# Will this change to a Trainium2 kernel pass its check?

The kernel runs 3 model parts in a row (fnetb, mingru, cerebras) on the 8 cores of one Trainium2 chip. It is written with Tile and Bass and kept as a source tree under src/, which a build step joins into one file. The check builds it, runs it in the instruction-level simulator with the race detector on, and compares the outputs with a reference. The source before the change passes.

## The change

~~~diff
--- a/src/common/core.py
+++ b/src/common/core.py
@@ -21,6 +21,7 @@
         self.listed += self.table + self.stream.landed
         self.together = [self.first, self.small, self.late, *self.table]
         self.free = {}
+        self.marks = {}
         self.evacuated = [[] for _ in range(8)]
         self.kept = 0
         self.held = {}
--- a/src/common/stream.py
+++ b/src/common/stream.py
@@ -1,6 +1,6 @@
 from src.common.arena import REGION
 from src.common.tick import Tick, wait, waits
-UNIT, UNITS, SEMS, DEPTH = 1536, REGION["ring"][1] // 1536, 24, 5
+UNIT, UNITS, SEMS, DEPTH = 1536, REGION["ring"][1] // 1536, 24, 6
 class Load:
     def __init__(self, name, source, shape, units, at):
         self.name, self.source, self.shape, self.units, self.at = name, source, shape, units, at
@@ -12,7 +12,7 @@
         self.flying = []
     def list(self, rows):
         for row in rows:
-            if len(row) == 5:
+            if len(row) != 4:
                 self.rows.append(row)
                 continue
             name, source, shape, units = row
@@ -27,7 +27,11 @@
         c = self.core
         for _ in range(min(most, len(self.rows) - self.next)):
             row = self.rows[self.next]
-            if isinstance(row, tuple):
+            if isinstance(row, tuple) and len(row) == 1:
+                if row[0] not in c.marks:
+                    return
+                wait(c.SP, *c.marks[row[0]])
+            elif isinstance(row, tuple):
                 if row[4] not in c.free:
                     return
                 self.hold()
--- a/src/plan.py
+++ b/src/plan.py
@@ -13,9 +13,11 @@
     ins, values = core.ins, core.mem["values"]
     keys = lambda first, last: cerebras.keys(ins, first, last)
     early, later = (lambda a, b: cerebras.values(ins, values, a, b, "values, first half")), (lambda a, b: cerebras.values(ins, values, a, b, "values, second half"))
-    gates = mingru.gates(ins)
-    rows = fnetb.tables(ins) + fnetb.up(ins) + keys(0, 2) + fnetb.down(ins) + keys(2, 8) + gates[:4] + early(0, 8)
-    rows += gates[4:] + mingru.sides(ins) + mingru.up(ins) + mingru.down(ins) + keys(8, 16) + later(8, 16)
-    rows += cerebras.heads(ins) + cerebras.dense(ins)
+    up, down, sides, gated, heads = fnetb.up(ins), fnetb.down(ins), mingru.sides(ins), mingru.up(ins), cerebras.heads(ins)
+    rows = fnetb.tables(ins) + up[:2] + keys(0, 2) + [("pair0",)] + up[2:] + down[:3] + [("shared0",)]
+    rows += down[3:] + keys(2, 7) + [("pair1",)] + keys(7, 8) + mingru.gates(ins) + sides[:3] + [("shared1",)]
+    rows += sides[3:] + early(0, 8) + gated[:2] + [("ends",)] + keys(8, 14) + gated[2:3] + [("pair2",)]
+    rows += gated[3:] + mingru.down(ins) + [("shared2",)] + keys(14, 16) + later(8, 16) + [("pair3",)]
+    rows += heads[:3] + [("rows",)] + heads[3:] + cerebras.dense(ins)
     core.stream.list(rows)
 
--- a/src/schedule.py
+++ b/src/schedule.py
@@ -16,19 +16,17 @@
     plan.stream(c)
     c.turned, c.keys = [], Keys(c)
     gathers = [c.nc.dram_tensor(f"gather{i}", [1024, 768], BF) for i in (0, 1)]
-    with c.section("up to attention"):
+    for e in range(4):
+        c.marks[f"pair{e}"], c.marks[f"shared{e}"] = (c.links.pair[e], 16), (c.links.shared[e], 16)
+    c.marks["ends"] = (c.links.ends, 16)
+    with c.section("all layers"):
         fnet_layer(c)
         gates_part(c, gathers[0])
         gated_part(c)
         attention(c, hand_over(c), gathers[1])
-    stores.store(c, outs[0][:, :], gathers[0][:, :])
-    stores.store(c, outs[1][:, :], gathers[1][:, :])
-    with c.section("output and mlp"):
-        last.load(c)
-        output.exchange(c, output.project(c))
-        c.stream.pump()
-        dense.down(c, dense.up(c, widen.flip(c, widen.normalize(c))))
-        last.finish(c)
+        dense_part(c)
+    for out, gathered in zip(outs, gathers):
+        stores.store(c, out[:, :], gathered[:, :])
     stores.store(c, outs[2][:, :], c.mem["all_y"][:].rearrange("p r d -> p (r d)"))
 def fnet_layer(c):
     tables.load(c)
@@ -94,19 +92,20 @@
     sided = sides.end(c, mem["xt1"], begun)
     carry.exchange(c, joined)
     c.stream.pump()
-    c.keys.flip("aaaaaaaa")
-    counts = trail.trail(c, carry.combine(c, carry.receive(c)), sided)
-    c.keys.flip("aaaa")
+    received = carry.receive(c)
+    c.stream.pump()
+    c.keys.flip("aaaaaa")
+    counts = trail.trail(c, carry.combine(c, received), sided)
     c.stream.pump()
     product = lambda s: out.product(c, s, "go", 6, lambda f: (c.dve, counts[s, f]), "out_bias")
     sums.send(c, 2, product(1))
     product(0)
 def gated_part(c):
     mem = c.mem
-    c.keys.flip("aaa")
+    c.keys.flip("aaaaaa")
     summed = sums.receive(c, 2)
     c.stream.pump()
-    c.keys.flip("aaaa")
+    c.keys.flip("aaaaaa")
     ready = turn_over(c, 2, summed, mingru.EPS, False, mem["xt0"], mingru.MLP_GAIN, keep=mem["keep"])
     counts = gated.up(c, mem["xt0"], ready)
     c.stream.pump()
@@ -120,6 +119,7 @@
     wait(c.POOL, c.dve, d)
     keep = c.mem["keep"]
     v = c.links.fan_out(c.links.rows, c.mem["row_in"][:], lambda r: keep[64 * (r % 2) : 64 * (r % 2) + 64, :])
+    c.marks["rows"] = (c.pool, v)
     c.sliced = c.links.fan_out(c.links.slices, c.mem["x_slice"][:], lambda r: keep[:, 192 * (r % 4) : 192 * (r % 4) + 192])
     c.holds(c.pool, *c.names("keep", "row_in", "x_slice"))
     return v
@@ -145,10 +145,10 @@
     mixed = mix.cached(c, weights.columns(c, d, a))
     preload.preload(c, F.Gelu_apprx_tanh)
     mix.exchange(c, mixed)
-    first_used_later(c)
-def first_used_later(c):
-    tensors = c.names("x_sent", "x_own", "all_x", "end_bias", "wide_rows", "h2_t", "hidden3", "partial", "parts", "y_own", "all_y")
-    c.POOL.clobber_nop([c.POOL.lower_ap(t[:]) for t in tensors])
-    c.pool.by(c.POOL.nop())
-    c.holds(c.pool, *tensors)
+def dense_part(c):
+    last.load(c)
+    output.exchange(c, output.project(c))
+    c.stream.pump()
+    dense.down(c, dense.up(c, widen.flip(c, widen.normalize(c))))
+    last.finish(c)
 
~~~

## Review

The diff raises DEPTH from 5 to 6, adds one-element rows that make SP wait on c.marks, and returns from the loop when a mark is absent. This look at the whole of src/common/stream.py asks how DEPTH, SEMS, hold and the ring units order a load against the readers of the bytes it overwrites.

~~~text
$ cat -n src/common/stream.py | sed -n '1,80p'
1	from src.common.arena import REGION
2	from src.common.tick import Tick, wait, waits
3	UNIT, UNITS, SEMS, DEPTH = 1536, REGION["ring"][1] // 1536, 24, 5
4	class Load:
5	    def __init__(self, name, source, shape, units, at):
6	        self.name, self.source, self.shape, self.units, self.at = name, source, shape, units, at
7	        self.tensor, self.landed, self.ready, self.freed = None, None, 0, None
8	class Stream:
9	    def __init__(self, core):
10	        self.core, self.landed = core, [Tick(core.tc, f"load{i}") for i in range(SEMS)]
11	        self.rows, self.loads, self.by_name, self.next, self.head, self.issued = [], [], {}, 0, 0, 0
12	        self.flying = []
13	    def list(self, rows):
14	        for row in rows:
15	            if len(row) == 5:
16	                self.rows.append(row)
17	                continue
18	            name, source, shape, units = row
19	            if self.head % UNITS + units > UNITS:
20	                self.head += UNITS - self.head % UNITS
21	            load = Load(name, source, shape, units, self.head)
22	            self.head += units
23	            self.rows.append(load)
24	            self.loads.append(load)
25	            self.by_name[name] = load
26	    def pump(self, most=99):
27	        c = self.core
28	        for _ in range(min(most, len(self.rows) - self.next)):
29	            row = self.rows[self.next]
30	            if isinstance(row, tuple):
31	                if row[4] not in c.free:
32	                    return
33	                self.hold()
34	                waits(c.SP, c.free[row[4]])
35	                tick = c.cached[len(self.flying) % len(c.cached)]
36	                self.flying.append((tick, tick.by(c.SP.dma_start(out=row[3], in_=row[1]), 16)))
37	                c.holds(tick, row[2])
38	            elif not self.ring_load(row):
39	                return
40	            self.next += 1
41	    def hold(self):
42	        if len(self.flying) >= DEPTH:
43	            wait(self.core.SP, *self.flying[-DEPTH])
44	    def ring_load(self, load):
45	        c, i = self.core, self.issued
46	        over = [x for x in self.loads[:i] if x.at < load.at + load.units - UNITS and x.at + x.units > load.at - UNITS]
47	        if i >= SEMS:
48	            over.append(self.loads[i - SEMS])
49	        if any(x.freed is None for x in over):
50	            return False
51	        self.hold()
52	        load.tensor = c.mem.place(load.name, "ring", load.at % UNITS * UNIT, load.shape)
53	        for x in over:
54	            wait(c.SP, c.pe, x.freed)
55	        load.landed = self.landed[i % SEMS]
56	        load.ready = load.landed.by(c.SP.dma_start(out=load.tensor[:], in_=load.source), 16)
57	        self.flying.append((load.landed, load.ready))
58	        c.holds(load.landed, load.tensor)
59	        self.issued += 1
60	        return True
61	    def use(self, name):
62	        load = self.by_name[name]
63	        assert load.tensor is not None, f"{name} has not been issued: its place is still taken"
64	        wait(self.core.PE, load.landed, load.ready)
65	        return load.tensor
66	    def free(self, *names):
67	        for name in names:
68	            load = self.by_name[name]
69	            load.freed = self.core.pe.n
70	            self.core.holds(self.core.pe, load.tensor)
~~~

Lines 41 to 43 wait only on the flight DEPTH back, and line 35 picks a cached tick by the count of flights modulo len(c.cached), so six open flights could share a tick if c.cached is short. This look at src/common/core.py, which the diff also edits, asks how long c.cached is and what listed, together, holds and section do.

~~~text
$ cat -n src/common/core.py | sed -n '1,80p'
1	from src.common.arena import Arena
2	from src.common.columns import Columns
3	from src.common.exchange import Links
4	from src.common.stream import Stream
5	from src.common.tick import Tick
6	class Core:
7	    def __init__(self, tc, ins, outs):
8	        self.tc, self.nc, self.ins, self.outs = tc, tc.nc, ins, outs
9	        nc = tc.nc
10	        self.PE, self.ACT, self.DVE, self.POOL, self.SP = nc.tensor, nc.scalar, nc.vector, nc.gpsimd, nc.sync
11	        self.pe, self.act, self.dve, self.pool = (Tick(tc, n) for n in ("pe", "act", "dve", "pool"))
12	        self.first, self.small, self.late = (Tick(tc, n) for n in ("first", "small", "late"))
13	        self.cached = [Tick(tc, f"cached{i}") for i in range(6)]
14	        self.table = [Tick(tc, f"table{i}") for i in range(5)]
15	        self.mem = Arena(nc)
16	        self.bank = self.mem.banks
17	        self.columns = Columns(self)
18	        self.stream = Stream(self)
19	        self.links = Links(self)
20	        self.listed = [self.pe, self.act, self.dve, self.pool, self.first, self.small, self.late, *self.cached]
21	        self.listed += self.table + self.stream.landed
22	        self.together = [self.first, self.small, self.late, *self.table]
23	        self.free = {}
24	        self.evacuated = [[] for _ in range(8)]
25	        self.kept = 0
26	        self.held = {}
27	    def section(self, name):
28	        return Section(self, name)
29	    def holds(self, tick, *tensors):
30	        assert tick.n > tick.base, tick.name
31	        self.held.update({(id(t), tick.name): (tick, tick.n, t) for t in tensors})
32	    def names(self, *names):
33	        return [self.mem[n] for n in names]
34	class Section:
35	    def __init__(self, core, name):
36	        self.core, self.name = core, name
37	    def __enter__(self):
38	        c = self.core
39	        for t in c.listed:
40	            t.base, t.seen = t.n, {}
41	        self.done, c.held = {}, {}
42	        self.ctx = c.tc.tile_critical(name=self.name, done=self.done)
43	        return self.ctx.__enter__()
44	    def __exit__(self, *error):
45	        c = self.core
46	        for tick, n, t in c.held.values():
47	            n = tick.n if tick in c.together else n
48	            self.done.setdefault((tick.sem, n - tick.base), []).append(t[:])
49	        for t in c.listed:
50	            if t.n > t.base:
51	                self.done.setdefault((t.sem, t.n - t.base), [])
52	        return self.ctx.__exit__(*error)
~~~

Line 13 gives c.cached six ticks, and hold with DEPTH 6 waits for the flight six back before that tick is used again, so cached ticks alone stay apart. Apart from rows, the new marks name c.links.pair, shared and ends with a count of 16. This look at src/common/exchange.py, imported on line 3, asks who increments those links, by how much, and whether any is cleared.

~~~text
$ cat -n src/common/exchange.py | sed -n '1,80p'
1	from concourse.libnrt import PhysicalAddress
2	from concourse.replica_groups import get_dma_mask_from_physical, logical_to_physical_core_id
3	from src.common.tick import Tick, wait
4	ARMS = 128
5	def route(arm, rank):
6	    there = PhysicalAddress.from_phys(logical_to_physical_core_id(arm.logical - arm.logical % 8 + rank))
7	    return dict(pid=there.pnc, routing_id=there.rid, dma_engine_mask=get_dma_mask_from_physical(arm.pa.phys, there.phys))
8	def engines(to):
9	    return bin(to["dma_engine_mask"]).count("1")
10	class Links:
11	    def __init__(self, core):
12	        tick = lambda name: Tick(core.tc, name, fresh=True)
13	        self.core = core
14	        self.sent, self.lent, self.cast, self.read = (tick(n) for n in ("sent", "lent", "cast", "read"))
15	        self.pair, self.shared = ([tick(f"{n}{e}") for e in range(4)] for n in ("pair", "shared"))
16	        self.ends, self.mix, self.x, self.parts = (tick(n) for n in ("ends_in", "mix_in", "x_in", "parts_in"))
17	        self.rows, self.slices = tick("rows_in"), tick("slices_in")
18	        self.hello = tick("hello")
19	        self.root = [tick(f"root{i}") for i in range(3)]
20	        self.reads = dict.fromkeys(range(8), 0)
21	    def to_pair(self, arrived, read, theirs, mine):
22	        c = self.core
23	        for arm in c.POOL.switch_core_id(n=ARMS):
24	            c.POOL.remote_dma(theirs, mine, arrived.sem, read.sem, **route(arm, arm.logical % 8 ^ 1))
25	        arrived.arrives(16)
26	        read.arrives(16)
27	        return c.pool.by(c.POOL.nop())
28	    def gather(self, arrived, theirs, mine):
29	        self.broadcast(arrived, theirs, mine, repeat="R p f -> S p R f")
30	    def scatter(self, arrived, theirs, mine):
31	        self.broadcast(arrived, theirs, mine, rearrange="R p (S f) -> S p R f")
32	    def broadcast(self, arrived, theirs, mine, **pattern):
33	        c, G = self.core, self.core.POOL
34	        G.remote_dma_broadcast_einops(theirs, mine, arrived.sem, self.cast.sem, **pattern)
35	        self.cast.arrives(G.remote_dma_broadcast_local_sem_inc)
36	        arrived.arrives(16)
37	        wait(G, *self.cast.now)
38	        c.pool.by(G.nop())
39	    def arms(self, send, landed=None):
40	        c, after = self.core, dict(self.reads)
41	        for arm in c.POOL.switch_core_id(n=ARMS):
42	            rank = arm.logical % 8
43	            sent = send(arm, rank)
44	            after[rank] = self.reads[rank] + sent
45	            if sent:
46	                c.POOL.wait_ge(self.read.sem, after[rank])
47	            if landed:
48	                landed(rank)
49	        self.reads = after
50	        return c.pool.by(c.POOL.nop())
51	    def transfer(self, arm, rank, arrived, theirs, mine):
52	        to = route(arm, rank)
53	        self.core.POOL.remote_dma(theirs, mine, arrived.sem, self.read.sem, **to)
54	        return engines(to)
55	    def fan_out(self, arrived, theirs, mine):
56	        G, transfer = self.core.POOL, self.transfer
57	        send = lambda arm, rank: sum(transfer(arm, r, arrived, theirs, mine(r)) for r in range(8)) if rank == 0 else 0
58	        return self.arms(send, lambda rank: G.wait_ge(arrived.sem, 16 if rank < 4 else 8))
59	    def to_root(self, i, theirs, mine):
60	        G, arrived = self.core.POOL, self.root[i]
61	        send = lambda arm, rank: self.transfer(arm, 0, arrived, theirs(rank), mine)
62	        return self.arms(send, lambda rank: G.wait_ge(arrived.sem, 96) if rank == 0 else None)
63	    def greet(self):
64	        c, t = self.core, self.core.mem["hello"]
65	        v = c.dve.by(c.DVE.memset(t[:, 0:8], 0.0))
66	        wait(c.POOL, c.dve, v)
67	        send = lambda arm, rank: self.transfer(arm, rank ^ 1, self.hello, t[:, 8:16], t[:, 0:8])
68	        self.arms(send, lambda rank: c.POOL.wait_ge(self.hello.sem, 16))
69	        c.holds(c.dve, t)
70	        c.holds(c.pool, t)
~~~

Lines 21 to 27 give each pair semaphore 16 per send and no line there clears it; lines 32 to 38 do the same for broadcasts. Open hazard: SP may sit at a mark while loads behind it feed the send it awaits. This look at src/schedule.py, the diff's main file, asks where each exchange stands among the pumps and key flips.

~~~text
$ cat -n src/schedule.py | sed -n '8,87p'
8	from src.common.flip import flip
9	from src.common.tick import wait, waits
10	from src.fnetb import angles, columns, config as fnetb, down, finish, tables, tokens, up
11	from src.mingru import biases, carry, config as mingru, gates, out, sides, trail, up as gated
12	F = mybir.ActivationFunctionType
13	def run(tc, ins, outs):
14	    c = Core(tc, ins, outs)
15	    plan.place(c)
16	    plan.stream(c)
17	    c.turned, c.keys = [], Keys(c)
18	    gathers = [c.nc.dram_tensor(f"gather{i}", [1024, 768], BF) for i in (0, 1)]
19	    with c.section("up to attention"):
20	        fnet_layer(c)
21	        gates_part(c, gathers[0])
22	        gated_part(c)
23	        attention(c, hand_over(c), gathers[1])
24	    stores.store(c, outs[0][:, :], gathers[0][:, :])
25	    stores.store(c, outs[1][:, :], gathers[1][:, :])
26	    with c.section("output and mlp"):
27	        last.load(c)
28	        output.exchange(c, output.project(c))
29	        c.stream.pump()
30	        dense.down(c, dense.up(c, widen.flip(c, widen.normalize(c))))
31	        last.finish(c)
32	    stores.store(c, outs[2][:, :], c.mem["all_y"][:].rearrange("p r d -> p (r d)"))
33	def fnet_layer(c):
34	    tables.load(c)
35	    consts.load(c)
36	    c.columns.load()
37	    c.stream.pump(most=8)
38	    tables.load_rows(c)
39	    biases.load(c)
40	    prepare.load(c)
41	    c.stream.pump()
42	    consts.build(c)
43	    tables.spread_rows(c)
44	    c.links.greet()
45	    preload.prepare(c)
46	    angles.turn(c, 0)
47	    angles.turn(c, 1)
48	    for k in range(8):
49	        if k + 2 < 8:
50	            angles.turn(c, k + 2)
51	        tokens.add(c, k)
52	    ready = tokens.evacuate(c)
53	    sums.send(c, 0, columns.product(c, 1, ready))
54	    columns.product(c, 0, ready)
55	    preload.preload(c, F.Gelu_apprx_tanh)
56	    c.columns.build()
57	    biases.build(c)
58	    c.keys.flip("aa")
59	    summed = sums.receive(c, 0)
60	    c.stream.pump()
61	    xt = c.mem["xt0"]
62	    c.keys.flip("aaaa")
63	    ready = turn_over(c, 0, summed, fnetb.EPS, True, xt, fnetb.GAIN, fnetb.BIAS)
64	    hid = up.up(c, xt, ready)
65	    c.stream.pump()
66	    sums.send(c, 1, down.product(c, 1, xt, hid))
67	    down.product(c, 0, xt, hid)
68	def turn_over(c, e, ready, eps, centred, xt, gain, bias=None, keep=None):
69	    pieces = norm.halves(c)
70	    v = norm.stats(c, pieces, eps, centred, ready, keep)
71	    return sums.share(c, e, xt, flip(c, xt, norm.scale(c, pieces, centred, v), gain, bias))
72	def gates_part(c, gather):
73	    mem = c.mem
74	    c.keys.flip("aaaaaa")
75	    summed = sums.receive(c, 1)
76	    c.stream.pump()
77	    v = norm.stats(c, norm.halves(c), fnetb.EPS, True, summed)
78	    kept = finish.rows(c, v)
79	    v = finish.mean_square(c, kept, mingru.EPS)
80	    pieces = [mem["keep"][:, 384 * h : 384 * h + 384] for h in (0, 1)]
81	    wait(c.ACT, c.dve, kept[1])
82	    c.keys.flip("aaaaaaaaaaaa")
83	    scaled = norm.scale(c, pieces, False, v)
84	    ready = sums.share(c, 1, mem["xt1"], flip(c, mem["xt1"], scaled, mingru.GAIN))
85	    c.links.to_root(0, lambda r: gather[128 * r : 128 * r + 128, :], mem["keep"][:])
86	    c.holds(c.pool, mem["keep"], gather)
87	    c.holds(c.dve, mem["keep"])
~~~

Line 41 pumps without limit before the send of line 53, and lines 58 and 62 call c.keys.flip with two and four letters before turn_over shares exchange 0, while the new plan puts keys(2,7) behind shared0. This look at src/cerebras/keys.py, from c.keys in the diff, asks how many key loads each letter a consumes and when PE frees them.

~~~text
$ cat -n src/cerebras/keys.py | sed -n '1,60p'
1	from src.common import ring
2	from src.common.tick import wait
3	BANKS = 48
4	class Keys:
5	    def __init__(self, core):
6	        self.core, self.n = core, 0
7	    def flip(self, engines):
8	        c = self.core
9	        out = c.mem["flipped_keys"][:]
10	        for letter in engines:
11	            i, part = divmod(self.n, 3)
12	            w, at = c.stream.use(f"key{i}"), 4 + self.n % 4
13	            bank = ring.take(c, at)
14	            for q in (0, 1):
15	                for s in (0, 1):
16	                    to = bank[:, 256 * q : 256 * q + 256].rearrange("p (f s n) -> p s f n", f=2, s=2)[:, s]
17	                    lhsT = w[:, 2 * part + q, 128 * s : 128 * s + 128]
18	                    ins = c.PE.matmul(to, lhsT=lhsT, rhs=c.mem["ident"][:].rearrange("p (f n) -> p f n", f=2), start=True, stop=True)
19	            v = c.pe.by(ins)
20	            c.holds(c.pe, bank, c.mem["ident"], c.stream.by_name[f"key{i}"].tensor)
21	            if part == 2:
22	                c.stream.free(f"key{i}")
23	            eng, tick = (c.ACT, c.act) if letter == "a" else (c.DVE, c.dve)
24	            wait(eng, c.pe, v)
25	            piece = out[:, 4 * self.n : 4 * self.n + 4, :].rearrange("p f s -> p (f s)")
26	            tick.by(eng.copy(piece, bank[:]) if letter == "a" else eng.tensor_copy(piece, bank[:]))
27	            ring.done(c, at, tick)
28	            c.holds(tick, c.mem["flipped_keys"])
29	            self.n += 1
~~~

Line 11 takes three flips per key load and line 22 frees a key on its third flip, so the six flips of lines 58 and 62 use key0 and key1, ahead of shared0. The diff swaps 8+4+3+4 flips for 6+6+6, 19 for 18. This look at the rest of src/schedule.py asks where the remaining flips stand and whether 48 pieces are still made.

~~~text
$ cat -n src/schedule.py | sed -n '86,160p'
86	    c.holds(c.pool, mem["keep"], gather)
87	    c.holds(c.dve, mem["keep"])
88	    c.holds(c.act, mem["keep"])
89	    preload.preload(c, F.Sigmoid)
90	    waits(c.PE, ready[0])
91	    begun = sides.begin(c, mem["xt1"])
92	    waits(c.PE, ready[1])
93	    joined = carry.join(c, gates.forget_and_feed(c, mem["xt1"], lambda f: None))
94	    sided = sides.end(c, mem["xt1"], begun)
95	    carry.exchange(c, joined)
96	    c.stream.pump()
97	    c.keys.flip("aaaaaaaa")
98	    counts = trail.trail(c, carry.combine(c, carry.receive(c)), sided)
99	    c.keys.flip("aaaa")
100	    c.stream.pump()
101	    product = lambda s: out.product(c, s, "go", 6, lambda f: (c.dve, counts[s, f]), "out_bias")
102	    sums.send(c, 2, product(1))
103	    product(0)
104	def gated_part(c):
105	    mem = c.mem
106	    c.keys.flip("aaa")
107	    summed = sums.receive(c, 2)
108	    c.stream.pump()
109	    c.keys.flip("aaaa")
110	    ready = turn_over(c, 2, summed, mingru.EPS, False, mem["xt0"], mingru.MLP_GAIN, keep=mem["keep"])
111	    counts = gated.up(c, mem["xt0"], ready)
112	    c.stream.pump()
113	    product = lambda s: out.product(c, s, "md", 8, lambda f: (c.dve, counts[f // 2, s]))
114	    sums.send(c, 3, product(1))
115	    product(0)
116	def hand_over(c):
117	    summed = sums.receive(c, 3)
118	    a, d = sums.copy(c, 0, c.mem["keep"], [n for _, n in summed])
119	    wait(c.POOL, c.act, a)
120	    wait(c.POOL, c.dve, d)
121	    keep = c.mem["keep"]
122	    v = c.links.fan_out(c.links.rows, c.mem["row_in"][:], lambda r: keep[64 * (r % 2) : 64 * (r % 2) + 64, :])
123	    c.sliced = c.links.fan_out(c.links.slices, c.mem["x_slice"][:], lambda r: keep[:, 192 * (r % 4) : 192 * (r % 4) + 192])
124	    c.holds(c.pool, *c.names("keep", "row_in", "x_slice"))
125	    return v
126	def attention(c, arrived, gather):
127	    mem = c.mem
128	    prepare.build(c)
129	    c.links.to_root(1, lambda r: gather[128 * r : 128 * r + 128, :], mem["keep"][:])
130	    c.holds(c.pool, mem["keep"], gather)
131	    c.stream.pump()
132	    while c.keys.n < BANKS:
133	        c.keys.flip("ad"[c.keys.n % 2])
134	        c.stream.pump()
135	    ready = intake.flip(c, intake.normalize(c, arrived))
136	    q, k = heads.query_and_key(c, ready)
137	    v = heads.value(c)
138	    preload.preload(c, F.Exp)
139	    multiplied = scores.multiply(c, q, k)
140	    scored = scores.cached(c, c.keys, q)
141	    new = scores.new(c, multiplied)
142	    c.stream.pump()
143	    d, a, spread = weights.rows(c, scored, new)
144	    mix.new(c, spread, v)
145	    mixed = mix.cached(c, weights.columns(c, d, a))
146	    preload.preload(c, F.Gelu_apprx_tanh)
147	    mix.exchange(c, mixed)
148	    first_used_later(c)
149	def first_used_later(c):
150	    tensors = c.names("x_sent", "x_own", "all_x", "end_bias", "wide_rows", "h2_t", "hidden3", "partial", "parts", "y_own", "all_y")
151	    c.POOL.clobber_nop([c.POOL.lower_ap(t[:]) for t in tensors])
152	    c.pool.by(c.POOL.nop())
153	    c.holds(c.pool, *tensors)
~~~

Line 132 flips until 48 pieces exist, so none is lost. Open hazards: links counted past 16, c.free rows (stream.py line 31) stopping the pump ahead of keys 8 to 13, and ticks reused by last.load once the second section's base is gone. This grep over src asks who waits on the links, sets c.free, and uses late, small and first.

~~~text
$ grep -rnE 'c\.(late|small|first)\b|c\.free\b|links\.(pair|shared|ends|rows|gather|to_pair)|to_pair\(|\.arrives|\.free\["' src
src/schedule.py:122:    v = c.links.fan_out(c.links.rows, c.mem["row_in"][:], lambda r: keep[64 * (r % 2) : 64 * (r % 2) + 64, :])
src/common/sums.py:28:    c.links.to_pair(c.links.pair[e], c.links.sent, into[:], out[:])
src/common/sums.py:32:    wait(c.PE, *c.links.pair[e].now)
src/common/sums.py:42:    c.links.to_pair(c.links.shared[e], c.links.lent, xt[:, 1], xt[:, 0])
src/common/sums.py:44:    return [ready, [c.links.shared[e].now]]
src/common/stream.py:31:                if row[4] not in c.free:
src/common/stream.py:34:                waits(c.SP, c.free[row[4]])
src/common/consts.py:10:    c.first.by(c.ACT.dma_start(out=c.mem["ident32"][:], in_=eye[:, :]), 16)
src/common/consts.py:11:    c.holds(c.first, c.mem["ident32"])
src/common/consts.py:15:    wait(c.DVE, *c.first.now)
src/common/columns.py:19:            c.small.by(c.ACT.dma_start(out=vecs[at : at + n, :], in_=source.rearrange("(r p) -> r p", p=128)), 16)
src/common/columns.py:20:        c.holds(c.small, vecs)
src/common/columns.py:23:        wait(c.PE, *c.small.now)
src/common/exchange.py:21:    def to_pair(self, arrived, read, theirs, mine):
src/common/exchange.py:25:        arrived.arrives(16)
src/common/exchange.py:26:        read.arrives(16)
src/common/exchange.py:35:        self.cast.arrives(G.remote_dma_broadcast_local_sem_inc)
src/common/exchange.py:36:        arrived.arrives(16)
src/fnetb/down.py:15:            wait(c.PE, *c.late.now)
src/fnetb/tokens.py:29:    c.free["values, first half"] = [c.pe.now]
src/fnetb/tables.py:26:    wait(c.PE, *c.first.now)
src/mingru/trail.py:17:    c.free["values, second half"] = [c.dve.now]
src/mingru/out.py:11:            terms.append((mem["ones"][:], lambda h: mem[bias][:, 384 * h : 384 * h + 384], c.late.now))
src/mingru/carry.py:28:    c.links.gather(c.links.ends, mem["steps_t"][:], mem["step_t"][:])
src/mingru/carry.py:35:    wait(c.PE, *c.links.ends.now)
src/cerebras/mix.py:26:    c.links.gather(c.links.mix, mem["all_mix"][:], mem["mix_t"][:])
src/cerebras/finish.py:10:    wait(c.PE, *c.late.now)
src/cerebras/heads.py:34:    wait(c.PE, *c.late.now)
src/cerebras/out.py:26:    c.links.gather(c.links.x, mem["all_x"][:], x[:])
~~~

Each pair link and shared links 0 to 2 are sent at sums.py lines 28 and 42, and ends at carry.py line 28. Both c.free names are set before attention, in tokens.py and trail.py. The late tick stays open. A further hazard: six flips now run between carry.receive and carry.combine. This look at src/mingru/carry.py asks which banks hold the received values then.

~~~text
$ cat -n src/mingru/carry.py | sed -n '1,66p'
1	from concourse import bass, mybir
2	from src.common import ring
3	from src.common.tick import wait
4	A = mybir.AluOpType
5	def in_order(core, tile, width):
6	    half = core.DVE.partition_id() % 2
7	    flat = tile[:].rearrange("p s c -> p (s c)")
8	    return flat[:, bass.ds(half * width, width)], flat[:, bass.ds((1 - half) * width, width)]
9	def join(core, v):
10	    c, V, step = core, core.DVE, core.mem["step"]
11	    first, second = in_order(c, c.mem["last"], 12)
12	    two = lambda ap: ap.rearrange("p (k f) -> p k f", k=2)
13	    wait(V, c.dve, v)
14	    v = c.dve.by(V.tensor_tensor(two(step[:]), two(first), second[:, 0:6].unsqueeze(1).broadcast_to([128, 2, 6]), op=A.mult))
15	    wait(V, c.dve, v)
16	    v = c.dve.by(V.tensor_tensor(step[:, 6:12], step[:, 6:12], second[:, 6:12], op=A.add))
17	    c.holds(c.dve, step, c.mem["last"])
18	    return v
19	def exchange(core, v):
20	    c, mem = core, core.mem
21	    bank = ring.take(c, 7)
22	    wait(c.PE, c.dve, v)
23	    w = c.pe.by(c.PE.transpose(bank[0:12, 0:128], mem["step"][:], mem["ident32"][:]))
24	    wait(c.DVE, c.pe, w)
25	    v = c.dve.by(c.DVE.tensor_copy(mem["step_t"][:], bank[0:12, 0:128]))
26	    ring.done(c, 7, c.dve)
27	    wait(c.POOL, c.dve, v)
28	    c.links.gather(c.links.ends, mem["steps_t"][:], mem["step_t"][:])
29	    c.holds(c.pe, *c.names("step", "ident32"), bank)
30	    c.holds(c.dve, mem["step_t"])
31	    c.holds(c.pool, mem["step_t"])
32	def receive(core):
33	    c, mem = core, core.mem
34	    bank = ring.take(c, 7)
35	    wait(c.PE, *c.links.ends.now)
36	    for r in range(8):
37	        ins = c.PE.transpose(bank[:, 12 * r : 12 * r + 12], mem["steps_t"][:, r, :], mem["ident32"][0:12, 0:12])
38	    c.holds(c.pe, mem["steps_t"], mem["ident32"], bank)
39	    return c.pe.by(ins)
40	def combine(core, received):
41	    c, V, out = core, core.DVE, core.mem["carries"]
42	    steps = c.bank[7][:, 0:96].rearrange("p (r k) -> p r k", r=8)
43	    both = lambda g, at: steps[:, 2 * g : 2 * g + 2, at : at + 6]
44	    slot = lambda g: out[:, g, :].rearrange("p (h c) -> p h c", h=2)
45	    pid = V.partition_id()
46	    V.memset(out[:, 0, :], 0.0)
47	    wait(V, c.pe, received)
48	    v = c.dve.by(V.tensor_copy(slot(1), both(0, 6)))
49	    for g in (1, 2):
50	        wait(V, c.dve, v)
51	        v = c.dve.by(V.tensor_tensor(slot(g + 1), slot(g), both(g, 0), op=A.mult))
52	        wait(V, c.dve, v)
53	        v = c.dve.by(V.tensor_tensor(slot(g + 1), slot(g + 1), both(g, 6), op=A.add))
54	    ring.done(c, 7, c.dve)
55	    wait(V, c.dve, v)
56	    entering = out[:].rearrange("p g c -> p (g c)")[:, bass.ds(pid * 6, 6)]
57	    first, second = in_order(c, c.mem["carry"], 6)
58	    ends, _ = in_order(c, c.mem["last"], 12)
59	    V.tensor_copy(first, entering)
60	    v = c.dve.by(V.tensor_tensor(second, entering, ends[:, 0:6], op=A.mult))
61	    wait(V, c.dve, v)
62	    v = c.dve.by(V.tensor_tensor(second, second, ends[:, 6:12], op=A.add))
63	    c.holds(c.dve, out, *c.names("carry", "last"))
64	    return v
~~~

Line 36 to 39 leave the received steps in bank 7 until combine reads them on DVE at lines 48 to 53, and ring.done comes only at line 54. The flips 24 to 29 now come between; keys.py line 12 sends flip 27 to bank 7. This look at src/common/ring.py, imported on line 2, asks whether take asserts, waits or passes when done is missing.

~~~text
$ cat -n src/common/ring.py | sed -n '1,40p'
1	from src.common.tick import waits
2	def take(core, i):
3	    waits(core.PE, core.evacuated[i])
4	    return core.bank[i]
5	def done(core, i, tick):
6	    core.evacuated[i] = [tick.now]
7	    core.holds(tick, core.bank[i])
~~~

take at lines 2 to 4 only waits for the last done of the bank, so flip 27 waits for nothing of combine: that hazard fires. Still open: the reordered stream may leave a load unissued (the assertion at stream.py line 63), and late. This grep over src, from the names used in plan.stream, asks the units of each load and the ring size.

~~~text
$ grep -rnE '"ring"|\(f?"(key|go|md|up|down|gate|side|table|g|s|m|u|d|h|w)[a-z_]*[0-9{]*[^,]*", |def (tables|up|down|gates|sides|keys|values|heads|dense)\(ins|stream\.free\(|loads? = \[' src
src/schedule.py:18:    gathers = [c.nc.dram_tensor(f"gather{i}", [1024, 768], BF) for i in (0, 1)]
src/common/arena.py:3:REGION = {"const": (0, 7168), "keys": (7168, 49152), "values": (56320, 49152), "ring": (105472, 67584), "act": (173056, 39744)}
src/common/stream.py:3:UNIT, UNITS, SEMS, DEPTH = 1536, REGION["ring"][1] // 1536, 24, 5
src/common/stream.py:52:        load.tensor = c.mem.place(load.name, "ring", load.at % UNITS * UNIT, load.shape)
src/common/exchange.py:14:        self.sent, self.lent, self.cast, self.read = (tick(n) for n in ("sent", "lent", "cast", "read"))
src/fnetb/down.py:20:        c.stream.free(*(f"fdown{k}" for k in range(6)))
src/fnetb/tables.py:21:    rows = (("gain_row", "fnetb_g_b0"), ("bias_row", "fnetb_b_b0"), ("down_bias", "fnetb_b_m0down"))
src/fnetb/tables.py:27:    for i, name in enumerate(("gain", "bias")):
src/fnetb/tables.py:34:    c.holds(c.act, *c.names("gain_rows", "bias_rows"), *c.bank[0:4])
src/fnetb/plan.py:10:def tables(ins):
src/fnetb/plan.py:12:def up(ins):
src/fnetb/plan.py:15:def down(ins):
src/fnetb/columns.py:17:        c.stream.free("cos_d", "sin_d")
src/fnetb/up.py:33:    c.stream.free(*(f"fup{k}" for k in range(6)))
src/fnetb/finish.py:9:    wide, keep, gain, bias = c.names("wide", "keep", "gain_rows", "bias_rows")
src/mingru/gates.py:32:    c.stream.free(*(f"g{n}{k}" for n in "fu" for k in range(3)))
src/mingru/gates.py:34:    c.holds(c.act, *c.names("decay", "drop", "forget_bias"), *c.bank[5:8])
src/mingru/gates.py:35:    c.holds(c.dve, *c.names("decay", "drop", "feed", "cols"))
src/mingru/config.py:3:COLUMNS = ("mingru_g_a", "mingru_b_u", "mingru_b_f", "mingru_g_m")
src/mingru/sides.py:25:    c.stream.free(*(f"gy{k}" for k in range(3)))
src/mingru/plan.py:14:def gates(ins):
src/mingru/plan.py:16:    return [(f"g{n}{k}", w[n][k], (128, 2, 768), 2) for k in range(3) for n in "fu"]
src/mingru/plan.py:17:def sides(ins):
src/mingru/plan.py:18:    return [(f"g{n}{k}", pairs(ins, f"mingru_w_{n}")[k], (128, 2, 768), 2) for n in "yo" for k in range(3)]
src/mingru/plan.py:19:def up(ins):
src/mingru/plan.py:20:    w = {n: ins[f"mingru_w_m{m}"].rearrange("(k c p) d -> k p c d", p=128, c=3) for n, m in (("mg", "gate"), ("mu", "up"))}
src/mingru/plan.py:21:    return [(f"{n}{k}", w[n][k], (128, 3, 1024), 4) for k in range(2) for n in ("mg", "mu")]
src/mingru/plan.py:22:def down(ins):
src/mingru/plan.py:23:    return [(f"md{k}", pairs(ins, "mingru_w_mdown")[k], (128, 2, 768), 2) for k in range(4)]
src/mingru/up.py:19:    w = {n: [c.stream.use(f"{n}{k}") for k in range(2)] for n in ("mg", "mu")}
src/mingru/up.py:29:        for j, name in enumerate(("mg", "mu")):
src/mingru/up.py:39:    c.stream.free(*(f"{n}{k}" for n in ("mg", "mu") for k in range(2)))
src/mingru/out.py:15:        c.stream.free(*(f"{name}{k}" for k in range(chunks // 2)))
src/mingru/carry.py:29:    c.holds(c.pe, *c.names("step", "ident32"), bank)
src/cerebras/widen.py:37:    c.holds(c.pe, *c.names("wide_rows", "ident"), *c.bank[0:4])
src/cerebras/plan.py:5:    "flipped_keys": ("keys", 0, (128, 192, 128), BF), "values": ("values", 0, (128, 96, 256), BF),
src/cerebras/plan.py:19:def keys(ins, first, last):
src/cerebras/plan.py:21:    return [(f"key{i}", source[:, 6 * i : 6 * i + 6, :], (128, 6, 256), 2) for i in range(first, last)]
src/cerebras/plan.py:22:def values(ins, tensor, first, last, key):
src/cerebras/plan.py:25:def heads(ins):
(52 lines in all)
~~~

arena.py line 3 gives the ring 67584 bytes, which is 44 units of 1536; keys, gates, sides and md loads take 2 units each and mg, mu loads 4. The grep showed fnetb's functions without sizes. This look at src/fnetb/plan.py asks for the units of tables, up and down.

~~~text
$ cat -n src/fnetb/plan.py | sed -n '1,30p'
1	from src.common.arena import BF, F32
2	LATER = 24576
3	TENSORS = {
4	    "cos_t": ("values", 0, (128, 2, 1024), BF), "sin_t": ("values", 4096, (128, 2, 1024), BF), "x_cols": ("values", 8192, (128, 8, 384), BF),
5	    "angles": ("values", 14336, (128, 8, 512), BF), "x_rows": ("values", LATER, (128, 768), BF), "mixed": ("values", LATER + 3072, (128, 3, 512), BF),
6	    "gain_rows": ("values", LATER + 6144, (128, 768), BF), "bias_rows": ("values", LATER + 7680, (128, 768), BF),
7	    "wide": ("values", LATER + 9216, (128, 768), F32), "gain_row": ("act", 23040, (1, 768), BF), "bias_row": ("act", 24576, (1, 768), BF),
8	    "down_bias": ("const", 2304, (1, 768), BF),
9	}
10	def tables(ins):
11	    return [(f"{t}_d", ins[f"fnetb_{t}_d"].rearrange("(c p) d -> p c d", p=128), (128, 3, 768), 3) for t in ("cos", "sin")]
12	def up(ins):
13	    w = ins["fnetb_w_m0up"]
14	    return [(f"fup{k}", w[128 * k : 128 * k + 128, :], (128, 1536), 2) for k in range(6)]
15	def down(ins):
16	    w = ins["fnetb_w_m0down"].rearrange("(k c p) d -> k p c d", p=128, c=2)
17	    return [(f"fdown{k}", w[k], (128, 2, 768), 2) for k in range(6)]
~~~

tables holds 2 rows and up[:2] plus keys(0,2) add 4, so pair0 is row seven of pump(most=8) at schedule.py line 37, before tables.load_rows, biases.load and prepare.load of lines 38 to 40. A deadlock stays possible if those loads sit on SP. This grep over src for DMA starts asks which engine issues each, and which tick last.load increments.

~~~text
$ grep -rnE 'dma_start|\bSP\b|"late"|\.late\b|\bfirst_used|def load' src
src/schedule.py:148:    first_used_later(c)
src/schedule.py:149:def first_used_later(c):
src/common/core.py:10:        self.PE, self.ACT, self.DVE, self.POOL, self.SP = nc.tensor, nc.scalar, nc.vector, nc.gpsimd, nc.sync
src/common/core.py:12:        self.first, self.small, self.late = (Tick(tc, n) for n in ("first", "small", "late"))
src/common/core.py:20:        self.listed = [self.pe, self.act, self.dve, self.pool, self.first, self.small, self.late, *self.cached]
src/common/core.py:22:        self.together = [self.first, self.small, self.late, *self.table]
src/common/stream.py:34:                waits(c.SP, c.free[row[4]])
src/common/stream.py:36:                self.flying.append((tick, tick.by(c.SP.dma_start(out=row[3], in_=row[1]), 16)))
src/common/stream.py:43:            wait(self.core.SP, *self.flying[-DEPTH])
src/common/stream.py:54:            wait(c.SP, c.pe, x.freed)
src/common/stream.py:56:        load.ready = load.landed.by(c.SP.dma_start(out=load.tensor[:], in_=load.source), 16)
src/common/consts.py:7:def load(core):
src/common/consts.py:10:    c.first.by(c.ACT.dma_start(out=c.mem["ident32"][:], in_=eye[:, :]), 16)
src/common/consts.py:23:        tick.by(eng.dma_start(out=core.mem[name][:], in_=source), 16)
src/common/columns.py:15:    def load(self):
src/common/columns.py:19:            c.small.by(c.ACT.dma_start(out=vecs[at : at + n, :], in_=source.rearrange("(r p) -> r p", p=128)), 16)
src/fnetb/down.py:15:            wait(c.PE, *c.late.now)
src/fnetb/tables.py:4:def load(core):
src/fnetb/tables.py:6:    pid = c.SP.partition_id()
src/fnetb/tables.py:14:                c.table[2 * i].by(c.SP.dma_start(out=mem[name][:, slot, at], in_=source), 16)
src/fnetb/tables.py:16:        c.table[2 * i + 1].by(c.SP.dma_start(out=mem["x_cols"][:, k, :], in_=x[:, k, bass.ds(half * 384, 384)]), 16)
src/fnetb/tables.py:18:    c.table[4].by(c.SP.dma_start(out=mem["x_rows"][:], in_=ins["fnetb_x"][bass.ds(pid * 128, 128), :]), 16)
src/fnetb/tables.py:20:def load_rows(core):
src/fnetb/tables.py:23:        consts.put(core, core.first if i < 2 else core.late, core.ACT, [(name, consts.row(core, source))])
src/mingru/biases.py:6:def load(core):
src/mingru/biases.py:7:    consts.put(core, core.late, core.ACT, [("out_bias", consts.row(core, "mingru_b_o"))])
src/mingru/out.py:11:            terms.append((mem["ones"][:], lambda h: mem[bias][:, 384 * h : 384 * h + 384], c.late.now))
src/cerebras/finish.py:5:def load(core):
src/cerebras/finish.py:6:    consts.put(core, core.late, core.ACT, [("end_bias", consts.row(core, "cerebras_b_down"))])
src/cerebras/finish.py:10:    wait(c.PE, *c.late.now)
src/cerebras/prepare.py:3:def load(core):
src/cerebras/prepare.py:4:    consts.put(core, core.late, core.ACT, [("v_bias", consts.row(core, "cerebras_b_v")), ("o_bias", consts.row(core, "cerebras_b_o"))])
src/cerebras/heads.py:34:    wait(c.PE, *c.late.now)
src/build.py:158:def load(name):
src/stores.py:3:    for arm in core.tc.SwitchCoreId([mybir.EngineType.SP], n=128):
src/stores.py:5:            core.SP.dma_start(out=out, in_=source)
~~~

The grep shows load_rows, biases.load and prepare.load passing ACT to consts.put, so the pair0 wait on SP does not hold them back; last.load's tick it did not settle by name, though cerebras/finish.py line 6 adds to late on ACT. Semaphore order on late stays open. The question for the check is whether flip 27 races with combine on bank 7.

## Verdict

1. The change merges the sections, reorders the stream behind SP marks, sets DEPTH to 6 and moves flips; in gates_part six flips now lie between carry.receive and carry.combine.
2. Before, schedule.py line 97 flipped before line 98 ran receive and combine together, so no flip came between receive's transposes and combine's reads.
3. Flips before that point are 2+4+6+12 = 24 (lines 58, 62, 74, 82). keys.py line 12 uses bank 4 + n % 4, so flips 24 to 29 use banks 4, 5, 6, 7, 4, 5. Flip 27 writes bank 7.
4. carry.py lines 34 to 39 put the steps in bank 7; DVE reads them at lines 48 to 53, and ring.done follows at line 54. ring.take (ring.py line 3) makes PE wait for the last recorded done, here exchange's at carry.py line 26. PE therefore waits for nothing of combine, whose line 47 orders only the start of its reads. Overwrite and reads are unordered: this fires.
5. Cached ticks: six in core.py line 13 against DEPTH 6, closed by stream.py lines 41 to 43.
6. Deadlock at pair0: row seven of pump(most=8), but the later constant loads use ACT (tables.py line 23, biases.py line 7, prepare.py line 4), and key0 and key1 precede it. The later marks were only partly followed and remain open, likely harmless.
7. The late tick in the merged section stays open; it weighs less.

Forecast: data race.

## The check

~~~text
tile_stack_fnetb_mingru_cerebras.py: 52 modules, 1641 lines
E   concourse.bass_interp.WorkerRaceCondition: Worker process crashed during simulation: 1 (exit code 1), 2 (exit code 1), 3 (exit code 1), 4 (exit code 1), 5 (exit code 1), 6 (exit code 1), 7 (exit code 1), 8 (exit code 1)
E   Worker 1 raised bass_rust.PsumBankConflict: PSUM bank conflict (core 0): PE WRITE(bank7) and the earlier DVE READ(bank7) both use PSUM bank 7, partitions 0-31, and nothing orders them: the earlier instruction is DVE instruction #101 and engine PE is only synchronized with DVE instructions through #95. Two engines may not access one 2048-byte PSUM bank within the same 32-partition quadrant at the same time, reads included and whether or not their bytes overlap (here partitions 0-127 on DVE and 0-127 on PE): the bank is one single-ported RAM per partition and the hardware does not arbitrate. On trn2 the NEFF runs to completion and NRT reports TRAINIUM_NC_ERROR_TYPE_PSUM_COLLISION (NRT_EXEC_COMPLETED_WITH_ERR, code 1004), a colliding read can return corrupted data and a colliding Activation or DVE write is mostly dropped; measured for every pairing of a PE write, an Activation read or write and a DVE read or write in one block, clean across quadrants and across banks. Order the two with a semaphore wait, or put them on different banks. (neuron-cc's scheduler fences such pairs, in a 
E   Prior Instruction I-3328 : DVE TensorTensor wait:S[dve]>=67 out=[dt.float32@timed_kernel/carries_135_set+36:[[48, 128], [1, 12]]] in=[dt.float32@timed_kernel/carries_135_set+36:[[48, 128], [1, 12]], dt.float32@bank7_set+54:[[512, 128], [12, 2], [1, 6]]] op=AluOpType.add  update:S[dve]++1 layer=timed_kernel
E   Current Instruction I-3296 :  PE Matmult wait:S[load13]>=32 out=[dt.float32@bank7_set:[[512, 128], [128, 2], [1, 64]]] in=[dt.bfloat16@timed_kernel/ident_95_set:[[128, 128], [1, 128]], dt.bfloat16@timed_kernel/key9_2158_set:[[1536, 128], [1, 128]]] start_tensor_calc=True stop_tensor_calc=True tile_size=(128, 128) tile_position=(0, 0)  layer=timed_kernel
E   Prior READ AP: PhysicalAccessPattern(ap=[[512, 128], [12, 2], [1, 6]], offset=54, dtype=dt.float32, dynamic_ap_info=None, memref='bank7', memsetref='bank7_set', shape_register=None, bass_ap=None)
E   Current WRITE AP: PhysicalAccessPattern(ap=[[512, 128], [128, 2], [1, 64]], offset=0, dtype=dt.float32, dynamic_ap_info=None, memref='bank7', memsetref='bank7_set', shape_register=None, bass_ap=None)
E   Prior Instruction Traceback:
E     File "test_sim_stack_fnetb_mingru_cerebras.py", line 1161, in test_tile_stack_fnetb_mingru_cerebras
E       _rtest()
E     File "test_sim_stack_fnetb_mingru_cerebras.py", line 867, in test_tile_stack_fnetb_mingru_cerebras
E       _ret = tile_stack_fnetb_mingru_cerebras_kernel(tc, ins, outs)
E     File "src/main.py:17, in tile_stack_fnetb_mingru_cerebras_kernel
E       schedule__run(tc, ins, outs)
E     File "src/schedule.py:24, in schedule__run
E       schedule__gates_part(c, gathers[0])
E     File "src/schedule.py:98, in schedule__gates_part
E       counts = mingru_trail__trail(c, mingru_carry__combine(c, received), sided)
E     File "src/mingru/carry.py:53, in mingru_carry__combine
E       v = c.dve.by(V.tensor_tensor(slot(g + 1), slot(g + 1), both(g, 6), op=mingru_carry__A.add))
E   Current Instruction Traceback:
E     File "test_sim_stack_fnetb_mingru_cerebras.py", line 1161, in test_tile_stack_fnetb_mingru_cerebras
E       _rtest()
E     File "test_sim_stack_fnetb_mingru_cerebras.py", line 867, in test_tile_stack_fnetb_mingru_cerebras
E       _ret = tile_stack_fnetb_mingru_cerebras_kernel(tc, ins, outs)
E     File "src/main.py:17, in tile_stack_fnetb_mingru_cerebras_kernel
E       schedule__run(tc, ins, outs)
E     File "src/schedule.py:24, in schedule__run
E       schedule__gates_part(c, gathers[0])
E     File "src/schedule.py:97, in schedule__gates_part
E       c.keys.flip("aaaaaa")
E     File "src/cerebras/keys.py:18, in flip
E       ins = c.PE.matmul(to, lhsT=lhsT, rhs=c.mem["ident"][:].rearrange("p (f n) -> p f n", f=2), start=True, stop=True)
E   (The other workers' errors are in this exception's `raised`, and on stderr.)
1 failed
~~~

## Finding the cause

The check answered yes: PE's flip write to bank 7 conflicts with combine's DVE read at carry.py line 53, as laid out. Moving the flips after combine would order them by ring.done of line 54, provided trail depends on no flip between. This look at src/mingru/trail.py, named at schedule.py line 98, asks which engines and banks trail uses.

~~~text
$ cat -n src/mingru/trail.py | sed -n '1,50p'
1	from concourse import mybir
2	from src.common.tick import wait
3	A = mybir.AluOpType
4	def trail(core, carried, sided):
5	    c, mem, V = core, core.mem, core.DVE
6	    wait(V, c.dve, carried)
7	    wait(V, c.act, sided)
8	    counts = {}
9	    for s in (1, 0):
10	        at = slice(128 * s, 128 * s + 128)
11	        for f in range(6):
12	            t = mem["trail"][:, f % 2, at]
13	            v = c.dve.by(V.scalar_tensor_tensor(t, mem["product"][:, f, at], mem["carry"][:, s, f : f + 1], mem["state"][:, f, at], op0=A.mult, op1=A.add))
14	            wait(V, c.dve, v)
15	            counts[s, f] = c.dve.by(V.tensor_tensor(mem["hidden"][:, f, at], t, mem["side"][:, f, at], op=A.mult))
16	    c.holds(c.dve, *c.names("trail", "product", "state", "carry", "side", "hidden"))
17	    c.free["values, second half"] = [c.dve.now]
18	    return counts
~~~

The verdict left the late tick open, with cerebras/finish.py line 6 adding to it on ACT and line 10 waiting on PE. This look at src/cerebras/finish.py asks what orders the end_bias load, now in one section, with the earlier users of that memory, since that could be the next message after the bank conflict is cured.

~~~text
$ cat -n src/cerebras/finish.py | sed -n '1,40p'
1	from concourse import mybir
2	from src.common import consts
3	from src.common.tick import wait
4	A = mybir.AluOpType
5	def load(core):
6	    consts.put(core, core.late, core.ACT, [("end_bias", consts.row(core, "cerebras_b_down"))])
7	def finish(core):
8	    c, mem, out = core, core.mem, core.bank[4][:, 0:192]
9	    c.links.scatter(c.links.parts, mem["parts"][:], mem["partial"][:])
10	    wait(c.PE, *c.late.now)
11	    c.PE.matmul(out, lhsT=mem["ones"][:], rhs=mem["end_bias"][:], start=True, stop=False)
12	    wait(c.PE, *c.links.parts.now)
13	    for r in range(8):
14	        ins = c.PE.matmul(out, lhsT=mem["ident"][:], rhs=mem["parts"][:, r, :], start=False, stop=r == 7)
15	    wait(c.DVE, c.pe, c.pe.by(ins))
16	    v = c.dve.by(c.DVE.tensor_tensor(mem["y_own"][:], out, mem["x_own"][:], op=A.add))
17	    wait(c.POOL, c.dve, v)
18	    c.links.to_root(2, lambda r: mem["all_y"][:, r, :], mem["y_own"][:])
19	    c.holds(c.pe, *c.names("parts", "ident", "ones", "end_bias"), c.bank[4])
20	    c.holds(c.dve, *c.names("x_own", "y_own"), c.bank[4])
21	    c.holds(c.pool, *c.names("partial", "y_own", "all_y"))
~~~

The diff drops first_used_later, whose tensors include end_bias, all_x and parts. This look at src/cerebras/plan.py, seen in the grep for the ring and keys regions, asks where those tensors lie and which earlier tensors share their bytes.

~~~text
$ cat -n src/cerebras/plan.py | sed -n '1,40p'
1	from src.common.arena import BF, F32
2	TENSORS = {
3	    "v_bias": ("const", 5440, (1, 384), BF), "o_bias": ("const", 6208, (1, 192), BF), "ones32": ("const", 6592, (128, 1), F32),
4	    "parity": ("const", 6624, (128, 192), BF),
5	    "flipped_keys": ("keys", 0, (128, 192, 128), BF), "values": ("values", 0, (128, 96, 256), BF),
6	    "row_in": ("act", 16896, (64, 768), BF), "rows_in": ("act", 23040, (64, 768), BF), "stat_in": ("act", 39584, (64, 8), F32),
7	    "raw_in": ("act", 39616, (64, 12), F32), "all_mix": ("act", 25728, (128, 8, 192), BF), "parts": ("act", 25728, (128, 8, 192), BF),
8	    "all_x": ("act", 6144, (128, 8, 102), F32), "x_sent": ("act", 29600, (128, 102), F32), "h_t": ("act", 3072, (128, 12, 64), BF), "q_t": ("act", 4608, (128, 192), BF),
9	    "k_t": ("act", 4992, (128, 192), BF), "qk": ("act", 5376, (128, 192), F32), "new_v": ("act", 24576, (64, 384), BF),
10	    "spread": ("act", 25344, (64, 3, 64), BF), "scores": ("act", 0, (128, 192), F32), "weights": ("act", 768, (64, 384), F32),
11	    "twice": ("act", 23040, (64, 3, 2, 128), BF), "weights_t": ("act", 37728, (128, 2, 192), BF), "mix_t": ("act", 38496, (128, 192), BF),
12	    "x_own": ("act", 28800, (128, 192), F32), "end_bias": ("act", 30368, (1, 192), BF),
13	    "x_slice": ("act", 30752, (128, 192), BF), "peak": ("act", 31136, (64, 16), F32), "y_own": ("act", 31200, (128, 192), BF),
14	    "wide_rows": ("act", 31584, (128, 1536), BF), "h2_t": ("act", 0, (128, 12, 128), BF), "hidden3": ("act", 3072, (128, 6, 128), BF),
15	    "partial": ("act", 34656, (128, 1536), BF), "all_y": ("act", 0, (128, 8, 192), BF),
16	}
17	def two_by_two(source):
18	    return source.rearrange("b h s e -> (b h s e)").rearrange("(q p x) -> p q x", p=128, x=256)
19	def keys(ins, first, last):
20	    source = two_by_two(ins["cerebras_k_past"])
21	    return [(f"key{i}", source[:, 6 * i : 6 * i + 6, :], (128, 6, 256), 2) for i in range(first, last)]
22	def values(ins, tensor, first, last, key):
23	    source = two_by_two(ins["cerebras_v_past"])
24	    return [(f"value{i}", source[:, 6 * i : 6 * i + 6, :], tensor, tensor[:, 6 * i : 6 * i + 6, :], key) for i in range(first, last)]
25	def heads(ins):
26	    fours = lambda name: ins[name].rearrange("(k c p) d -> k p c d", p=128, c=4)
27	    return [(f"c{n}{k}", fours(f"cerebras_w_{n}")[k], (128, 4, 384), 2) for n in "qkv" for k in range(3)]
28	def dense(ins):
29	    up = ins["cerebras_w_up"].rearrange("(k c p) d -> k p c d", p=128, c=2)
30	    down = ins["cerebras_w_down"].rearrange("(k p) d -> k p d", p=128)
31	    rows = [("co", ins["cerebras_w_o"].rearrange("(c p) d -> p c d", p=128), (128, 12, 192), 3)]
32	    return rows + [(f"cu{k}", up[k], (128, 2, 768), 2) for k in range(6)] + [(f"cd{k}", down[k], (128, 1536), 2) for k in range(6)]
~~~

trail runs on DVE alone with no bank, end_bias lies at 30368 of act, and parts shares 25728 with all_mix; what ordered end_bias against earlier tensors there those lines did not show. The question now is whether calling combine before the six flips clears the conflict on bank 7 and leaves another message.

The message names a PE write to bank 7 from keys.py line 18 (key9, flip 27) and the DVE read of carry.py line 53, with PE synchronized only through DVE #95. The changed schedule.py calls receive, then flip of six, then combine. receive writes its steps to bank 7; flips 24 to 29 use banks 4, 5, 6, 7, 4, 5, and ring.take for flip 27 finds only the older done of exchange (carry.py line 26), because combine's ring.done at line 54 has not yet been called. Thus PE overwrites the received steps while DVE may still read them. The change set it off by placing the flips between receive and combine. With combine called first, flip 27 waits for line 54's count, and the flips still follow receive on PE.

~~~diff
--- a/src/schedule.py
+++ b/src/schedule.py
@@ -94,8 +94,9 @@
     c.stream.pump()
     received = carry.receive(c)
     c.stream.pump()
+    carried = carry.combine(c, received)
     c.keys.flip("aaaaaa")
-    counts = trail.trail(c, carry.combine(c, received), sided)
+    counts = trail.trail(c, carried, sided)
     c.stream.pump()
     product = lambda s: out.product(c, s, "go", 6, lambda f: (c.dve, counts[s, f]), "out_bias")
     sums.send(c, 2, product(1))
~~~

The conflict on bank 7 should be gone, since flip 27 then waits on DVE for the last read of combine, and DVE's own order is unchanged. The kernel likely passes; the least certain part is the merged section, where the clobber of the late tensors was dropped.

~~~text
tile_stack_fnetb_mingru_cerebras.py: 52 modules, 1642 lines
Relative error of output 0 in the simulator: 3.646e-03
Relative error of output 1 in the simulator: 6.318e-03
Relative error of output 2 in the simulator: 7.431e-03
1 passed
~~~

The fix was run again with one part left out at a time (lines of the changed kernel):
- src/schedule.py:97: needed; without it: E   NameError: name 'carried' is not defined
- src/schedule.py:98: needed; without it: E   concourse.bass_interp.WorkerRaceCondition: Worker process crashed during simulation: 1 (exit code 1), 2 (exit code 1), 3 (exit code 1), 4 (exit code 1), 5 (exit code 1), 6 (exit code 1), 7 (exit c

## Why

In the changed schedule.py, six key flips stood between carry.receive and carry.combine. receive leaves its transposes in bank 7, and combine reads them on DVE before it calls ring.done. Flips 24 to 29 take banks 4, 5, 6, 7, 4 and 5. For flip 27, ring.take found only the done recorded by carry.exchange, so nothing ordered PE's write after combine's reads. The check reported a PSUM bank conflict on bank 7 between keys.py line 18 and carry.py line 53, under WorkerRaceCondition. With combine called before these flips and nothing else altered, the kernel passed. In these runs, a flip into bank 7 issued between receive and combine's ring.done failed, while flips before receive or after combine held.

Read before the verdict: src/common/stream.py:1-80, src/common/core.py:1-80, src/common/exchange.py:1-80, src/schedule.py:8-87, src/cerebras/keys.py:1-60, src/schedule.py:86-160, src/mingru/carry.py:1-66, src/common/ring.py:1-40, src/fnetb/plan.py:1-30.
